# Will this change to a Trainium2 kernel pass its check?

The kernel runs 3 model parts in a row (gemma270, modernb, openelm) on the 8 cores of one Trainium2 chip. It is written with Tile and Bass and kept as a source tree under src/, which a build step joins into one file. The check builds it, runs it in the instruction-level simulator with the race detector on, and compares the outputs with a reference. The source before the change passes.

## The change

~~~diff
--- a/src/modernb/attend.py
+++ b/src/modernb/attend.py
@@ -22,10 +22,9 @@
         if a >= len(self.score_banks):
             pe.wait_ge(self.sem["exp"], a - len(self.score_banks) + 1)
         out = self.score_banks[a % len(self.score_banks)][:, 0:512]
-        for part in range(2):
-            pick = core.tile(f"m.keys{part}")[:, :, a, :].rearrange("p r (j i) -> p j r i", i=16)
-            pe.matmul(out[:, cols(part, 256)], core.tile("m.q")[:, a].rearrange("p s n -> p (s n)"), pick, start=part == 0, stop=False, skip_group_check=True)
-        pe.matmul(out, core.tile("ident")[:], core.tile("m.mask")[:], start=False, stop=True, skip_group_check=True).then_inc(self.sem["scores"], 1)
+        pick = core.tile("m.keys")[:, :, a, :].rearrange("p r (j i) -> p j r i", i=16)
+        pe.matmul(out, core.tile("m.q")[:, a].rearrange("p s n -> p (s n)"), pick, start=True, stop=False)
+        pe.matmul(out, core.tile("ident")[:], core.tile("m.mask")[:], start=False, stop=True).then_inc(self.sem["scores"], 1)
     def top(self, a):
         v = self.core.nc.vector
         v.wait_ge(self.sem["scores"], a + 1)
@@ -67,7 +66,7 @@
             pe.wait_ge(self.sem["act_out"], a - 1)
             pe.wait_ge(self.sem["dve_out"], a - 1)
         for j in range(KEY_TILES):
-            done = pe.matmul(self.mix_banks[a % 2][:, 0:P], self.core.tile(f"m.vals{j // 2}")[:, j % 2, cols(a)], self.pt[a % 2][:, j, :], start=j == 0, stop=j == KEY_TILES - 1)
+            done = pe.matmul(self.mix_banks[a % 2][:, 0:P], self.core.tile("m.vals")[:, j, cols(a)], self.pt[a % 2][:, j, :], start=j == 0, stop=j == KEY_TILES - 1)
         done.then_inc(self.sem["mixed"], 1)
     def out(self, a, half):
         nc, rows = self.core.nc, slice(64 * half, 64 * half + 64)
@@ -76,7 +75,7 @@
         op(self.core.tile("m.mix")[rows, a, :], self.mix_banks[a % 2][rows, rows]).then_inc(self.sem[sem], 1)
     def run(self):
         core, sem = self.core, self.sem
-        tiles = [core.tile(t) for t in ("m.q", "m.keys0", "m.keys1", "m.mask", "m.vals0", "m.vals1", "m.mix", "ident")]
+        tiles = [core.tile(t) for t in ("m.q", "m.keys", "m.mask", "m.vals", "m.mix", "ident")]
         done = {(sem[k], PAIRS // 2 if k.endswith("copy") else PAIRS): [] for k in SIGNALS}
         work = [*self.score_banks, *self.turn_banks, *self.mix_banks, *self.p, *self.pt, self.tops, self.totals, self.invs]
         done[(sem["act_out"], PAIRS)] = done[(sem["dve_out"], PAIRS)] = tiles + work
--- a/src/modernb/config.py
+++ b/src/modernb/config.py
@@ -1,5 +1,4 @@
 TOKENS = 64
-HALF = 32
 DIM = 768
 DIM_TILES = 6
 PAIRS = 6
--- a/src/modernb/plan.py
+++ b/src/modernb/plan.py
@@ -1,10 +1,10 @@
 from src.common.arena import Buf
 from src.common.hw import BF16, F32, I32
 from src.common.stream import rows_of
-from src.modernb.config import DIM_TILES, HALF, HIDDEN_TILES, TOKENS
+from src.modernb.config import DIM_TILES, HIDDEN_TILES, TOKENS
 def buffers():
     n = TOKENS
-    b = [
+    return [
         Buf("m.turn_rows", [2, 4, 32], BF16, "late", "late", parts=n),
         Buf("m.turn_raw", [2, 32], BF16, "load", "late", parts=n),
         Buf("m.cos", [n], F32, "late", "m.qkv"),
@@ -15,23 +15,18 @@
         Buf("m.x", [DIM_TILES, n], BF16, "g1.postA", "m.out"),
         Buf("m.x1", [DIM_TILES, n], F32, "m.out", "m.ffn"),
         Buf("m.xb", [DIM_TILES, n], BF16, "m.out", "m.out"),
-        Buf("m.h", [DIM_TILES, n], BF16, "g1.postA", "m.qkv"),
-        Buf("m.q", [DIM_TILES, 2, n], BF16, "g1.postA", "m.att"),
+        Buf("m.h", [DIM_TILES, n], BF16, "m.qkv", "m.qkv"),
+        Buf("m.k", [DIM_TILES, n], BF16, "m.qkv", "m.att"),
+        Buf("m.v", [768], BF16, "m.qkv", "m.att", parts=n),
+        Buf("m.q", [DIM_TILES, 2, n], BF16, "m.qkv", "m.att"),
+        Buf("m.keys", [8, DIM_TILES, n], BF16, "g1.ffnB", "m.att"),
+        Buf("m.vals", [4, 768], BF16, "g1.ffnB", "m.att"),
         Buf("m.mix", [DIM_TILES, n], BF16, "m.att", "m.out"),
         Buf("m.h2", [DIM_TILES, n], BF16, "m.out", "m.ffn"),
         Buf("m.hid", [HIDDEN_TILES, n], BF16, "m.ffn", "m.ffn"),
         Buf("m.y", [DIM_TILES, n], BF16, "m.ffn", "end"),
         Buf("m.y_rows", [768], BF16, "m.ffn", "end", parts=n),
     ]
-    for part in range(2):
-        first = "m.qkv" if part else "g1.postA"
-        b += [
-            Buf(f"m.k{part}", [DIM_TILES, HALF], BF16, first, "m.att"),
-            Buf(f"m.v{part}", [768], BF16, first, "m.att", parts=HALF),
-            Buf(f"m.keys{part}", [8, DIM_TILES, HALF], BF16, "g1.attB", "m.att"),
-            Buf(f"m.vals{part}", [2, 768], BF16, "g1.attB", "m.att"),
-        ]
-    return b
 def weights(ins):
     w = lambda name: ins[f"modernb_{name}"][:, :]
     return [
--- a/src/modernb/qkv.py
+++ b/src/modernb/qkv.py
@@ -4,51 +4,48 @@
 from src.common.hw import ACT, ALU, BF16, F32, P
 from src.common.matmul import chain, cols, project
 from src.common.order import as_written
-from src.modernb.config import DIM_TILES, G_A, HALF, TOKENS
+from src.modernb.config import DIM_TILES, G_A, TOKENS
 from src.modernb.norm import layer_norm
-def cut_of(part):
-    return slice(part * HALF, (part + 1) * HALF)
-def exchange(core, part):
-    return Exchange(core, [core.tile(f"m.{t}{part}") for t in ("keys", "vals")], 2)
+def exchange(core):
+    return Exchange(core, [core.tile("m.keys"), core.tile("m.vals")], 2)
 def take(core, g, engine):
     last = min(g.first + g.size, 2 * TOKENS)
     src = core.tile("g.x" + g.tag)[:, :, 0 : last - g.first].rearrange("p k (i s) -> p k i s", s=2)[:, :, :, 1]
     dst = core.tile("m.x")[:, :, g.first // 2 : last // 2]
     engine.tensor_copy(dst[:, 0:5, :], src)
     engine.tensor_copy(dst[:, 5, :], src[:, 0, :])
-def turned(core, banks, weight, h, part, scale):
+def turned(core, banks, weight, h, scale):
     nc = core.nc
-    shape = [P, DIM_TILES, HALF]
-    ps = view(core.arena.bank(banks[0], [DIM_TILES * HALF]), DIM_TILES, HALF)
+    shape = [P, DIM_TILES, TOKENS]
+    ps = view(core.arena.bank(banks[0], [DIM_TILES * TOKENS]), DIM_TILES, TOKENS)
     for o in range(DIM_TILES):
         project(core, ps[:, o, :], weight, cols(o), h, DIM_TILES)
     x = core.tmp("m_raw", shape, BF16)
     nc.scalar.activation(x[:], ps, ACT.Copy, scale=scale)
     a, b = core.tmp("work_a", shape, F32), core.tmp("work_b", shape, F32)
-    spread = lambda t: core.tile(t)[:, cut_of(part)].unsqueeze(1).to_broadcast(shape)
+    spread = lambda t: core.tile(t)[:].unsqueeze(1).to_broadcast(shape)
     nc.vector.tensor_tensor(a[:], x[:], spread("m.cos"), ALU.mult)
     ps, done = rope.rotated(core, banks[1], x[:].rearrange("p k n -> p (k n)"))
-    nc.vector.tensor_tensor(b[:], ps.rearrange("p (k n) -> p k n", n=HALF), spread("m.sin"), ALU.mult)
+    nc.vector.tensor_tensor(b[:], ps.rearrange("p (k n) -> p k n", n=TOKENS), spread("m.sin"), ALU.mult)
     return a, b, done
-def keys_values(core, part, ex, banks, gap):
+def keys_values(core, ex, banks):
     nc, w = core.nc, core.stream
-    x, h = (core.tile(t)[:, :, cut_of(part)] for t in ("m.x", "m.h"))
-    k, v, keys, vals = (core.tile(f"m.{t}{part}") for t in ("k", "v", "keys", "vals"))
+    x, h, k, v, keys, vals = (core.tile("m." + t) for t in ("x", "h", "k", "v", "keys", "vals"))
     with as_written(core, "PE"):
-        layer_norm(core, h, x, x, G_A, banks[0:2], gap)
-        a, b, _ = turned(core, banks[1:3], w["m.w_k"], h, part, 1.0)
+        layer_norm(core, h[:], x[:], x[:], G_A, banks[0:2])
+        a, b, _ = turned(core, banks[1:3], w["m.w_k"], h, 1.0)
         nc.vector.tensor_tensor(k[:], a[:], b[:], ALU.add)
         ex.gather(keys[:].rearrange("p r k n -> p r (k n)"), k[:].rearrange("p k n -> p (k n)"), "R p f -> S p R f", keys)
         for half in range(2):
             ps, out = core.arena.bank(banks[half], [384]), slice(384 * half, 384 * half + 384)
-            chain(core, ps[0:HALF, 0:384], [(h[:, d, :], w["m.w_v"][:, d, out]) for d in range(DIM_TILES)])
-            nc.scalar.copy(v[:, out], ps[0:HALF, 0:384])
+            chain(core, ps[0:TOKENS, 0:384], [(h[:, d, :], w["m.w_v"][:, d, out]) for d in range(DIM_TILES)])
+            nc.scalar.copy(v[:, out], ps[0:TOKENS, 0:384])
         ex.gather(vals[:], v[:], "R (j i) e -> S (R i) j e", vals, i=16)
-def queries(core, part, banks):
+def queries(core, banks):
     with as_written(core, "PE"):
-        a, b, matmul = turned(core, banks, core.stream["m.w_q"], core.tile("m.h")[:, :, cut_of(part)], part, 0.125)
+        a, b, matmul = turned(core, banks, core.stream["m.w_q"], core.tile("m.h"), 0.125)
     for head in range(2):
         rows = slice(64 * head, 64 * head + 64)
-        done = core.nc.vector.tensor_tensor(core.tile("m.q")[rows, :, head, cut_of(part)], a[rows], b[rows], ALU.add)
+        done = core.nc.vector.tensor_tensor(core.tile("m.q")[rows, :, head, :], a[rows], b[rows], ALU.add)
     return matmul, done
 
--- a/src/schedule.py
+++ b/src/schedule.py
@@ -110,15 +110,11 @@
         g_attend.attend(core, 1, B)
         m_qkv.take(core, A, core.nc.gpsimd)
         core.nc.gpsimd.memset(core.tile("m.q")[:], 0.0)
-        ex = m_qkv.exchange(core, 0)
-        m_qkv.keys_values(core, 0, ex, (3, 3, 3), gap=0)
-        ex.close()
         g_project.project_out(core, 1, B)
-        _, done = m_qkv.queries(core, 0, (3, 3))
         g_output.send(core, A, (3, 3))
-    ex = m_qkv.exchange(core, 1)
+    ex = m_qkv.exchange(core)
     core.stream.release("g1.w_o")
-    ffn = Ffn(core, 1, B, [done])
+    ffn = Ffn(core, 1, B)
     core.stream.release(*g_plan.gated_weights(1))
     with behind(core, *ffn.end):
         ffn.add()
@@ -127,15 +123,15 @@
 def modernb(core, ex):
     weights = o_plan.weights(core.ins)
     core.stream.queue(weights[:1])
-    m_qkv.keys_values(core, 1, ex, (6, 5, 4), gap=1600)
+    m_qkv.keys_values(core, ex, (6, 5, 4))
     ex.close()
-    last = m_qkv.queries(core, 1, (6, 5))
+    last = m_qkv.queries(core, (6, 5))
     core.stream.release("m.w_k", "m.w_v", "m.w_q")
     with behind(core, *last):
         for n in range(5):
             o_cache.key_columns(core, n)
     core.stream.release("o.k_past")
-    core.stream.hold(core.tile("m.keys1"), core.tile("m.vals1"))
+    core.stream.hold(core.tile("m.keys"), core.tile("m.vals"))
     core.stream.queue([*weights[1:3], *o_plan.cache(core)[1:], *weights[3:]])
     m_attend.attend(core)
     m_project.project_out(core)
~~~

## Review

The diff merges the two-part key and value exchange of modernb into one, whose keys_values call stands after the gated block Ffn(1, B) in src/schedule.py. How does src/schedule.py order the phases around lines 110 to 127?

~~~text
$ cat -n src/schedule.py | sed -n '76,150p'
76	        g_load.mask(core)
77	    with behind(core, *last, sent):
78	        late_gains(core)
79	        late_tables(core)
80	    return second_layer(core, *first_layer(core))
81	def first_layer(core):
82	    g_attend.attend(core, 0, A)
83	    g_project.project_out(core, 0, A)
84	    ffn = Ffn(core, 0, A)
85	    with behind(core, *ffn.end):
86	        ffn.add(warm=False)
87	        g_attend.attend(core, 0, B)
88	    ex = g_qkv.exchange(core, 1)
89	    g_qkv.tables(core, 1)
90	    g_qkv.keys_values(core, 1, A, ex, gap=0)
91	    g_project.project_out(core, 0, B)
92	    core.stream.release("g0.w_o")
93	    _, turned = g_qkv.queries(core, 1, A)
94	    ffn = Ffn(core, 0, B, [turned])
95	    core.stream.release(*g_plan.gated_weights(0))
96	    return ffn, ex
97	def second_layer(core, before, ex):
98	    with behind(core, *before.end):
99	        before.add(warm=False)
100	        g_attend.attend(core, 1, A)
101	    g_qkv.keys_values(core, 1, B, ex, gap=0)
102	    ex.close()
103	    g_project.project_out(core, 1, A, warm=False)
104	    core.stream.hold(core.tile("g1.keysB"), core.tile("g1.valsB"))
105	    _, turned = g_qkv.queries(core, 1, B)
106	    core.stream.release("g1.w_k", "g1.w_v", "g1.w_q")
107	    ffn = Ffn(core, 1, A, [turned])
108	    with behind(core, *ffn.end):
109	        ffn.add(warm=False)
110	        g_attend.attend(core, 1, B)
111	        m_qkv.take(core, A, core.nc.gpsimd)
112	        core.nc.gpsimd.memset(core.tile("m.q")[:], 0.0)
113	        ex = m_qkv.exchange(core, 0)
114	        m_qkv.keys_values(core, 0, ex, (3, 3, 3), gap=0)
115	        ex.close()
116	        g_project.project_out(core, 1, B)
117	        _, done = m_qkv.queries(core, 0, (3, 3))
118	        g_output.send(core, A, (3, 3))
119	    ex = m_qkv.exchange(core, 1)
120	    core.stream.release("g1.w_o")
121	    ffn = Ffn(core, 1, B, [done])
122	    core.stream.release(*g_plan.gated_weights(1))
123	    with behind(core, *ffn.end):
124	        ffn.add()
125	        m_qkv.take(core, B, core.nc.vector)
126	    return ex
127	def modernb(core, ex):
128	    weights = o_plan.weights(core.ins)
129	    core.stream.queue(weights[:1])
130	    m_qkv.keys_values(core, 1, ex, (6, 5, 4), gap=1600)
131	    ex.close()
132	    last = m_qkv.queries(core, 1, (6, 5))
133	    core.stream.release("m.w_k", "m.w_v", "m.w_q")
134	    with behind(core, *last):
135	        for n in range(5):
136	            o_cache.key_columns(core, n)
137	    core.stream.release("o.k_past")
138	    core.stream.hold(core.tile("m.keys1"), core.tile("m.vals1"))
139	    core.stream.queue([*weights[1:3], *o_plan.cache(core)[1:], *weights[3:]])
140	    m_attend.attend(core)
141	    m_project.project_out(core)
142	    g_output.send(core, B, (5, 6))
143	    core.stream.release("m.w_o")
144	    o_cache.value_rows(core)
145	    core.stream.release("o.v_past")
146	    m_ffn.ffn(core)
147	    core.stream.release("m.w_gate", "m.w_up", "m.w_down")
148	def openelm(core):
149	    o_qkv.take(core)
150	    values = o_qkv.values(core, o_qkv.qkv(core))
~~~

Lines 111-112 stay in second_layer, so m.q is still cleared there, while the plan now starts m.q at m.qkv; keys_values now runs after Ffn(1, B), while the exchange is still opened ahead of it. From Buf in the plan.py hunk: how does src/common/arena.py place buffers by first and last phase, and does it order or refuse a use outside the span?

~~~text
$ cat -n src/common/arena.py | sed -n '1,80p'
1	from src.common.hw import BANK_BYTES, BANK_F32, BF16, F32, P, width
2	SBUF_BYTES = 207 * 1024
3	SCRATCH_BYTES = 27 * 1024 + 512
4	class Buf:
5	    def __init__(self, name, shape, dtype, first, last, parts=P):
6	        self.name, self.shape, self.dtype, self.first, self.last, self.parts = name, list(shape), dtype, first, last, parts
7	        size = width(dtype)
8	        for n in shape:
9	            size *= n
10	        self.bytes = -(-size // 32) * 32
11	        self.offset = None
12	def lay_out(bufs, stages):
13	    order = {s: i for i, s in enumerate(stages)}
14	    top, done = 0, []
15	    for b in sorted(bufs, key=lambda b: -b.bytes):
16	        lo, hi = order[b.first], order[b.last]
17	        assert lo <= hi, b.name
18	        near = sorted((d for d in done if order[d.first] <= hi and order[d.last] >= lo), key=lambda d: d.offset)
19	        at = 0
20	        for d in near:
21	            if at + b.bytes <= d.offset:
22	                break
23	            at = max(at, d.offset + d.bytes)
24	        b.offset = at
25	        done.append(b)
26	        top = max(top, at + b.bytes)
27	    return top
28	class Arena:
29	    def __init__(self, tc, stack, bufs, stages):
30	        self.bufs = {b.name: b for b in bufs}
31	        assert len(self.bufs) == len(bufs)
32	        self.fixed = lay_out(bufs, stages)
33	        self.ring_bytes = (SBUF_BYTES - SCRATCH_BYTES - self.fixed) // 64 * 64
34	        assert self.ring_bytes > 0
35	        self.sbuf = stack.enter_context(tc.sbuf_pool(name="arena", bufs=1))
36	        self.psum = stack.enter_context(tc.psum_pool(name="banks", bufs=1))
37	        self.at = 0
38	        self.count = 0
39	        self.tiles = {}
40	    def tile(self, name):
41	        if name not in self.tiles:
42	            b = self.bufs[name]
43	            self.tiles[name] = self.sbuf.tile([b.parts, *b.shape], b.dtype, name=f"a_{b.name}", tag=f"a_{b.name}", offset=b.offset)
44	        return self.tiles[name]
45	    def chunk(self, name, shape, dtype=BF16, parts=P):
46	        at, self.at = self.last_chunk = self.next_chunk(shape, dtype)
47	        return self.sbuf.tile([parts, *shape], dtype, name=f"w_{name}", tag=f"w_{name}", offset=self.fixed + at)
48	    def next_chunk(self, shape, dtype=BF16):
49	        size = width(dtype)
50	        for n in shape:
51	            size *= n
52	        size = -(-size // 64) * 64
53	        at = self.at if self.at + size <= self.ring_bytes else 0
54	        return at, at + size
55	    def bank(self, first, shape, dtype=F32, parts=P):
56	        size = width(dtype)
57	        for n in shape:
58	            size *= n
59	        banks = -(-size // BANK_BYTES)
60	        assert first + banks <= 8
61	        self.count += 1
62	        whole = self.psum.tile([P, banks * BANK_F32 * 4 // width(dtype)], dtype, name=f"b{first}_{self.count}", tag=f"b{first}_{self.count}", offset=first * BANK_BYTES)
63	        return whole
64	def view(tile, *dims, parts=P, start=0):
65	    n = 1
66	    for d in dims:
67	        n *= d
68	    flat = tile[0:parts, start : start + n]
69	    if len(dims) == 1:
70	        return flat
71	    names = "abcd"[: len(dims)]
72	    return flat.rearrange(f"p ({' '.join(names)}) -> p {' '.join(names)}", **dict(zip(names, dims)))
~~~

Placement in lay_out, lines 12-27, goes by size and phase span, and tile (40-44) opens a buffer at first use whatever its phase: m.q, cleared at src/schedule.py:112 ahead of m.qkv, may share bytes with a live tile. Hazards: those bytes, the gather counts, PSUM banks. Which Bufs with which spans exist in src?

~~~text
$ grep -rnE 'Buf\(|STAGES|stages' src
src/modernb/plan.py:8:        Buf("m.turn_rows", [2, 4, 32], BF16, "late", "late", parts=n),
src/modernb/plan.py:9:        Buf("m.turn_raw", [2, 32], BF16, "load", "late", parts=n),
src/modernb/plan.py:10:        Buf("m.cos", [n], F32, "late", "m.qkv"),
src/modernb/plan.py:11:        Buf("m.sin", [n], F32, "late", "m.qkv"),
src/modernb/plan.py:12:        Buf("m.key_pos", [512], I32, "late", "late"),
src/modernb/plan.py:13:        Buf("m.gap", [512], F32, "late", "late"),
src/modernb/plan.py:14:        Buf("m.mask", [512], BF16, "late", "m.att"),
src/modernb/plan.py:15:        Buf("m.x", [DIM_TILES, n], BF16, "g1.postA", "m.out"),
src/modernb/plan.py:16:        Buf("m.x1", [DIM_TILES, n], F32, "m.out", "m.ffn"),
src/modernb/plan.py:17:        Buf("m.xb", [DIM_TILES, n], BF16, "m.out", "m.out"),
src/modernb/plan.py:18:        Buf("m.h", [DIM_TILES, n], BF16, "g1.postA", "m.qkv"),
src/modernb/plan.py:19:        Buf("m.q", [DIM_TILES, 2, n], BF16, "g1.postA", "m.att"),
src/modernb/plan.py:20:        Buf("m.mix", [DIM_TILES, n], BF16, "m.att", "m.out"),
src/modernb/plan.py:21:        Buf("m.h2", [DIM_TILES, n], BF16, "m.out", "m.ffn"),
src/modernb/plan.py:22:        Buf("m.hid", [HIDDEN_TILES, n], BF16, "m.ffn", "m.ffn"),
src/modernb/plan.py:23:        Buf("m.y", [DIM_TILES, n], BF16, "m.ffn", "end"),
src/modernb/plan.py:24:        Buf("m.y_rows", [768], BF16, "m.ffn", "end", parts=n),
src/modernb/plan.py:29:            Buf(f"m.k{part}", [DIM_TILES, HALF], BF16, first, "m.att"),
src/modernb/plan.py:30:            Buf(f"m.v{part}", [768], BF16, first, "m.att", parts=HALF),
src/modernb/plan.py:31:            Buf(f"m.keys{part}", [8, DIM_TILES, HALF], BF16, "g1.attB", "m.att"),
src/modernb/plan.py:32:            Buf(f"m.vals{part}", [2, 768], BF16, "g1.attB", "m.att"),
src/schedule.py:11:STAGES = ["load"] + g_plan.STAGES[:2] + ["late"] + g_plan.STAGES[2:]
src/schedule.py:12:STAGES += ["o.cache", "m.qkv", "m.att", "m.out", "m.ffn", "o.qkv", "o.att", "o.out", "o.ffn", "end"]
src/schedule.py:15:        Buf("tables", [132], F32, "load", "late"),
src/schedule.py:16:        Buf("gain_rows", [128], BF16, "load", "load", parts=18),
src/schedule.py:17:        Buf("gain_rows2", [128], BF16, "load", "late", parts=70),
src/schedule.py:18:        Buf("gains", [88], F32, "load", "end"),
src/schedule.py:19:        Buf("ident", [128], BF16, "load", "end"),
src/schedule.py:20:        Buf("ones", [128], BF16, "load", "end"),
src/schedule.py:21:        Buf("zeros", [512], BF16, "load", "end"),
src/schedule.py:22:        Buf("head_ones", [128], BF16, "load", "end"),
src/schedule.py:23:        Buf("turn", [128], BF16, "late", "end"),
src/schedule.py:24:        Buf("owner", [4], BF16, "late", "end"),
src/schedule.py:25:        Buf("mine", [8], F32, "load", "end"),
src/schedule.py:26:        Buf("where", [2], F32, "load", "late"),
src/schedule.py:27:        Buf("eps", [8], F32, "load", "end"),
src/schedule.py:162:    arena = Arena(tc, stack, buffers(), STAGES)
src/common/arena.py:12:def lay_out(bufs, stages):
src/common/arena.py:13:    order = {s: i for i, s in enumerate(stages)}
src/common/arena.py:29:    def __init__(self, tc, stack, bufs, stages):
(87 lines in all)
~~~

The grep gave the modernb and common Bufs and that src/schedule.py:11-12 builds STAGES from g_plan.STAGES with o.cache just ahead of m.qkv, but its list was cut short of 87 lines. From g_plan (src/gemma270/plan.py): which stages and gated Bufs lie beside m.q?

~~~text
$ cat -n src/gemma270/plan.py | sed -n '1,64p'
1	from src.common.arena import Buf
2	from src.common.hw import BF16, F32, I32
3	from src.common.stream import rows_of
4	from src.gemma270.config import A, DIM_TILES, GROUPS, HIDDEN_TILES, LAYERS, TOKENS
5	STAGES = ["g0.preA", "g0.preB", "g0.attA", "g0.outA", "g0.ffnA", "g0.attB", "g0.postA", "g1.preA", "g0.outB", "g0.ffnB"]
6	STAGES += ["g1.attA", "g1.preB", "g1.outA", "g1.ffnA", "g1.attB", "g1.postA", "g1.outB", "g1.send", "g1.ffnB", "g1.postB"]
7	def buffers():
8	    n = TOKENS
9	    b = [
10	        Buf("g.x_rows", [2, 640], BF16, "load", "load", parts=80),
11	        Buf("g.turn_rows", [2, 2, 128], BF16, "load", "load", parts=80),
12	        Buf("g.cos", [n], F32, "load", "g1.preA"),
13	        Buf("g.sin", [n], F32, "load", "g1.preA"),
14	        Buf("g.key_pos", [256], I32, "load", "g0.preB"),
15	        Buf("g.mask", [256], BF16, "g0.preB", "g1.attB"),
16	    ]
17	    for g in GROUPS:
18	        b.append(Buf("g.x" + g.tag, [DIM_TILES, g.size], F32, "load", "g1.send" if g is A else "m.out"))
19	        first = "g1.send" if g is A else "m.out"
20	        b.append(Buf("g.y" + g.tag, [DIM_TILES, g.size], BF16, first, first))
21	        b.append(Buf("g.y_rows" + g.tag, [2, 640], BF16, first, "end", parts=g.size // 2))
22	    for i in range(LAYERS):
23	        for kind in ("qc", "qs", "kc", "ks"):
24	            b.append(Buf(f"g{i}.{kind}", [2, n], F32, f"g{i}.preA" if i == 0 else "g0.postA", f"g{i}.preB"))
25	        for g in GROUPS:
26	            s, t, m = f"g{i}.", g.tag, g.size
27	            early = "load" if i == 0 else "g0.ffnA"
28	            end = "attB" if g is A else "ffnB"
29	            b += [
30	                Buf(s + "h" + t, [DIM_TILES, m], BF16, s + "pre" + t, s + "pre" + ("B" if i == 0 else t)),
31	                Buf(s + "k" + t, [2, m], BF16, s + "pre" + t, s + "att" + t),
32	                Buf(s + "v" + t, [256], BF16, s + "pre" + t, s + "att" + t, parts=m),
33	                Buf(s + "q" + t, [2, g.blocks, 4, 32], BF16, s + "pre" + t, s + "att" + t),
34	                Buf(s + "qsq" + t, [2, g.blocks, 4, 32], BF16, s + "pre" + t, s + "att" + t),
35	                Buf(s + "rq" + t, [g.blocks], F32, s + "att" + t, s + "att" + t),
36	                Buf(s + "keys" + t, [8, 2, m], BF16, early, s + "attB"),
37	                Buf(s + "vals" + t, [g.key_tiles, 256], BF16, early, s + "attB"),
38	                Buf(s + "mix" + t, [2, 4, m], BF16, s + "att" + t, s + "out" + t),
39	                Buf(s + "h2" + t, [DIM_TILES, m], BF16, s + "out" + t, s + end),
40	                Buf(s + "r2" + t, [m], F32, s + "out" + t, s + end),
41	                Buf(s + "eps2" + t, [m], F32, s + "out" + t, f"g{i}.postA" if g is A else "g1.postB" if i else "g1.preB"),
42	                Buf(s + "hid" + t, [HIDDEN_TILES, m], BF16, s + "ffn" + t, s + end),
43	            ]
44	    return b
45	def weights(ins, i):
46	    w = lambda name: ins[f"gemma270_{name}"][i]
47	    s = f"g{i}."
48	    loads = [
49	        (s + "w_k", rows_of(w("w_k"), 5), [5, 256]),
50	        (s + "w_v", rows_of(w("w_v"), 5), [5, 256]),
51	        (s + "w_q", rows_of(w("w_q"), 5), [5, 1024]),
52	        (s + "w_o", rows_of(w("w_o"), 8), [8, 640]),
53	    ]
54	    for c in range(4):
55	        cols = slice(512 * c, 512 * c + 512)
56	        loads.append((f"{s}w_gate{c}", rows_of(w("w_gate")[:, cols], 5), [5, 512]))
57	        loads.append((f"{s}w_up{c}", rows_of(w("w_up")[:, cols], 5), [5, 512]))
58	        loads.append((f"{s}w_down{c}", rows_of(w("w_down")[cols, :], 4), [4, 640]))
59	    return loads
60	def gated_weights(i):
61	    return [f"g{i}.w_{kind}{c}" for c in range(4) for kind in ("gate", "up", "down")]
~~~

The remaining Bufs lie outside the printed list. From the spans that end at m.qkv or cross it: which openelm buffers of the plan are live in m.qkv and m.att?

~~~text
$ grep -rnE 'Buf\(' src/openelm
src/openelm/plan.py:8:        Buf("o.keys", [COUPLES, PAST + 1], BF16, "o.cache", "o.att"),
src/openelm/plan.py:9:        Buf("o.vals", [COUPLES, 8, 128], BF16, "m.out", "o.att", parts=120),
src/openelm/plan.py:10:        Buf("o.x", [6, SEQS], F32, "o.qkv", "o.out"),
src/openelm/plan.py:11:        Buf("o.h", [DIM_TILES, SEQS], BF16, "o.qkv", "o.qkv"),
src/openelm/plan.py:12:        Buf("o.qk", [8, SEQS], BF16, "o.qkv", "o.att"),
src/openelm/plan.py:13:        Buf("o.q", [COUPLES * ROWS], BF16, "o.qkv", "o.att"),
src/openelm/plan.py:14:        Buf("o.v", [256], BF16, "o.qkv", "o.att", parts=SEQS),
src/openelm/plan.py:15:        Buf("o.p", [PAST + 1], BF16, "o.att", "o.att", parts=ROWS),
src/openelm/plan.py:16:        Buf("o.pt", [8, ROWS], BF16, "o.att", "o.att", parts=120),
src/openelm/plan.py:17:        Buf("o.pt_new", [ROWS], BF16, "o.att", "o.att", parts=SEQS),
src/openelm/plan.py:18:        Buf("o.mix_x", [4, SEQS], BF16, "o.att", "o.out"),
src/openelm/plan.py:19:        Buf("o.mix_y", [4, SEQS], BF16, "o.att", "o.out", parts=64),
src/openelm/plan.py:20:        Buf("o.x2", [DIM_TILES * SEQS], F32, "o.out", "o.ffn"),
src/openelm/plan.py:21:        Buf("o.h2", [DIM_TILES * SEQS], BF16, "o.out", "o.ffn"),
src/openelm/plan.py:22:        Buf("o.x2_own", [DIM_TILES * ALL_SEQS], F32, "o.out", "o.ffn"),
src/openelm/plan.py:23:        Buf("o.h2_all", [8, DIM_TILES * SEQS], BF16, "o.out", "o.ffn"),
src/openelm/plan.py:24:        Buf("o.hid", [4, ALL_SEQS], BF16, "o.ffn", "o.ffn"),
src/openelm/plan.py:25:        Buf("o.part", [DIM_TILES * ALL_SEQS], BF16, "o.ffn", "end"),
src/openelm/plan.py:26:        Buf("o.parts", [8, DIM_TILES * ALL_SEQS], BF16, "o.out", "end"),
src/openelm/plan.py:27:        Buf("o.y", [DIM_TILES, ALL_SEQS], BF16, "end", "end"),
src/openelm/plan.py:28:        Buf("o.y_rows", [1536], BF16, "end", "end", parts=ALL_SEQS),
~~~

Printed: STAGES place g1.ffnB and g1.postB after g1.attB; the gated h2B, hidB, xB and eps2B end at or after g1.ffnB; o.keys starts at o.cache. Offsets need the sizes. Which values do DIM_TILES, HIDDEN_TILES, TOKENS, PAST, COUPLES and groups A and B have in the config files behind plan.py's import lines?

~~~text
$ grep -rnE '^(TOKENS|HALF|DIM|DIM_TILES|HIDDEN_TILES|GROUPS|LAYERS|A|B|A, B|PAST|COUPLES|KEY_TILES|PAIRS|SEQS|ROWS|ALL_SEQS)\b.*=|self\.(first|size|tag|blocks|key_tiles)\b.*=|Group\(|namedtuple' src
src/modernb/config.py:1:TOKENS = 64
src/modernb/config.py:2:HALF = 32
src/modernb/config.py:3:DIM = 768
src/modernb/config.py:4:DIM_TILES = 6
src/modernb/config.py:5:PAIRS = 6
src/modernb/config.py:6:HIDDEN_TILES = 9
src/modernb/config.py:7:KEY_TILES = 4
src/common/arena.py:6:        self.name, self.shape, self.dtype, self.first, self.last, self.parts = name, list(shape), dtype, first, last, parts
src/gemma270/config.py:1:LAYERS = 2
src/gemma270/config.py:2:DIM_TILES = 5
src/gemma270/config.py:3:DIM = 640
src/gemma270/config.py:6:HIDDEN_TILES = 16
src/gemma270/config.py:8:TOKENS = 160
src/gemma270/config.py:11:        self.tag, self.first, self.size = tag, first, size
src/gemma270/config.py:13:        self.blocks = size // 32
src/gemma270/config.py:15:        self.key_tiles = size // 16
src/gemma270/config.py:19:A = Group("A", 0, 64, 4, scores=(4, 5), turn=(0, 1), mix=6, out=3, sums=3, queries=(6,))
src/gemma270/config.py:20:B = Group("B", 64, 96, 2, scores=(4, 5, 6, 7), turn=(0, 1), mix=2, out=2, sums=1, queries=(6, 2))
src/gemma270/config.py:21:GROUPS = (A, B)
src/openelm/config.py:1:SEQS = 3
src/openelm/config.py:2:DIM = 1536
src/openelm/config.py:3:DIM_TILES = 12
src/openelm/config.py:7:PAST = 960
src/openelm/config.py:10:COUPLES = 5
src/openelm/config.py:11:ROWS = 36
src/openelm/config.py:13:ALL_SEQS = 24
src/openelm/cache.py:4:PAIRS = [((c, 0), (c, 1)) for c in range(3)] + [((0, 2), (1, 2)), ((2, 2),)]
~~~

The sizes are printed. By arena.py:15-25 m.keys lies at 0-6144, o.keys at 10240-19872, m.v at 6144-7680 and m.q at 7680-9216; g1.hidB (16*96*2 = 3072, stage g1.ffnB) goes above m.keys to 6144-9216, over cleared m.q. What does Tile do when a tile opens over an overlapping offset?

~~~text
$ grep -rnE 'overlap|[Dd]eadlock|released|use.after|stale' docs
(library or docs, not printed)
~~~

That search did not show what Tile does on overlap, but docs/SKILL.md lines 167 and 169 point to programming-models/02-tile.md for pool.tile with offset and for waits and deadlocks. How does that page treat a tile placed over another tile's bytes that is used again afterwards?

~~~text
$ grep -rnE 'offset=|evict|[Rr]eleas|Deadlock' docs/programming-models/02-tile.md
grep: docs/programming-models/02-tile.md: No such file or directory
~~~

That path does not exist, so the question stays open; the earlier docs results name pages below docs/trainium-docs. How does the Tile page below docs/trainium-docs/programming-models describe a tile opened at an offset over an older tile's bytes, and an older tile used again after that?

~~~text
$ grep -rnE 'offset=|offset.*(tile|pool)|[Oo]verlap.*tile|[Rr]eleas.*tile|Deadlock detected' docs/trainium-docs/programming-models/02-tile.md
(library or docs, not printed)
~~~

The Tile page, line 48, says that a tile's first write waits for the last use of tiles written earlier on its bytes. If g1.hidB is first written after the m.q memset, it waits for the later uses of m.q. Where is the hid tile of the gated block written, and where is the rest of m.q's use?

~~~text
$ grep -rnE 'hid\b|class Ffn|def (add|__init__|behind|attend)|m\.q"|\.x" \+|tile\("m\.(x|q|h)"|def tile|priority|manual_schedule' src
src/main.py:10:def tile_stack_gemma270_modernb_openelm_kernel(tc, ins, outs):
src/modernb/project.py:7:    nc, x, x1, xb = core.nc, core.tile("m.x"), core.tile("m.x1"), core.tile("m.xb")
src/modernb/plan.py:19:        Buf("m.q", [DIM_TILES, 2, n], BF16, "g1.postA", "m.att"),
src/modernb/plan.py:22:        Buf("m.hid", [HIDDEN_TILES, n], BF16, "m.ffn", "m.ffn"),
src/modernb/ffn.py:10:    h, hid = core.tile("m.h2"), core.tile("m.hid")
src/modernb/ffn.py:18:        downs = [[(acc[:, o, :], down[:, f, cols(o)], hid[:, f, :]) for o in range(DIM_TILES)] for f in tiles]
src/modernb/ffn.py:20:    end = core.gated.run("m.ffn", steps, TOKENS, RING, hid, ACT.Gelu_apprx_tanh, [h, bank])
src/modernb/attend.py:9:    def __init__(self, core):
src/modernb/attend.py:27:            pe.matmul(out[:, cols(part, 256)], core.tile("m.q")[:, a].rearrange("p s n -> p (s n)"), pick, start=part == 0, stop=False, skip_group_check=True)
src/modernb/attend.py:79:        tiles = [core.tile(t) for t in ("m.q", "m.keys0", "m.keys1", "m.mask", "m.vals0", "m.vals1", "m.mix", "ident")]
src/modernb/attend.py:98:def attend(core):
src/modernb/qkv.py:15:    src = core.tile("g.x" + g.tag)[:, :, 0 : last - g.first].rearrange("p k (i s) -> p k i s", s=2)[:, :, :, 1]
src/modernb/qkv.py:16:    dst = core.tile("m.x")[:, :, g.first // 2 : last // 2]
src/modernb/qkv.py:49:        a, b, matmul = turned(core, banks, core.stream["m.w_q"], core.tile("m.h")[:, :, cut_of(part)], part, 0.125)
src/modernb/qkv.py:52:        done = core.nc.vector.tensor_tensor(core.tile("m.q")[rows, :, head, cut_of(part)], a[rows], b[rows], ALU.add)
src/schedule.py:112:        core.nc.gpsimd.memset(core.tile("m.q")[:], 0.0)
src/common/acttable.py:4:    def __init__(self, core):
src/common/warm.py:6:    def __init__(self, core):
src/common/arena.py:5:    def __init__(self, name, shape, dtype, first, last, parts=P):
src/common/arena.py:29:    def __init__(self, tc, stack, bufs, stages):
src/common/arena.py:40:    def tile(self, name):
src/common/core.py:5:    def __init__(self, tc, ins, outs, arena, scratch):
src/common/core.py:13:    def tile(self, name):
src/common/gated.py:5:    def __init__(self, tiles, projections, weights, downs, down_weights):
src/common/gated.py:12:    def __init__(self, core):
src/common/gated.py:15:    def run(self, name, steps, n, banks, hid, func, uses, r=None, behind=()):
src/common/gated.py:29:            self.multiply(steps, views, gates, acts, hid, r)
src/common/gated.py:31:            done.setdefault((self.down, len(steps)), []).extend([hid, *uses])
src/common/gated.py:76:    def multiply(self, steps, views, gates, acts, hid, r):
src/common/gated.py:91:                    op = v.tensor_tensor(hid[0:m, f : f + cut.stop - cut.start, :], acts[(t - 1) % 2][0:m, cut, :], views[t - 1][1][0:m, cut, :], ALU.mult)
src/common/stream.py:4:    def __init__(self, core):
src/common/order.py:12:    return core.tc.manual_schedule(engines={names[e] for e in engines})
src/common/order.py:14:def behind(core, *earlier):
src/common/exchange.py:4:    def __init__(self, core, outs, sems):
src/gemma270/config.py:10:    def __init__(self, tag, first, size, hidden_step, **banks):
src/gemma270/output.py:8:    nc.gpsimd.tensor_copy(y[:], core.tile("g.x" + g.tag)[:])
src/gemma270/project.py:11:def add_normed(core, g, ps, sums, last, first_gain, plus=None, warm=True):
src/gemma270/project.py:12:    n, x, v = g.size, core.tile("g.x" + g.tag), core.nc.vector
src/gemma270/plan.py:18:        b.append(Buf("g.x" + g.tag, [DIM_TILES, g.size], F32, "load", "g1.send" if g is A else "m.out"))
src/gemma270/plan.py:42:                Buf(s + "hid" + t, [HIDDEN_TILES, m], BF16, s + "ffn" + t, s + end),
(56 lines in all)
~~~

The hid tile is passed to run in src/common/gated.py, line 15, is written at line 91 and listed in done at line 31; the m.q writes of queries are at src/modernb/qkv.py:52. Does gated.py open a section whose tiles Tile orders as a whole, and what makes its first hid write wait?

~~~text
$ cat -n src/common/gated.py | sed -n '12,91p'
12	    def __init__(self, core):
13	        self.core = core
14	        self.full, self.scaled, self.active, self.hidden, self.down = (core.tc.alloc_semaphore(f"gated_{k}") for k in ("full", "scaled", "active", "hidden", "down"))
15	    def run(self, name, steps, n, banks, hid, func, uses, r=None, behind=()):
16	        core, nc = self.core, self.core.nc
17	        most = max(len(s.tiles) for s in steps)
18	        ring = [core.arena.bank(b, [most * 2 * n]) for b in banks]
19	        acts = [core.tmp("act", [P, most, n], BF16) for _ in range(2)]
20	        gates = [core.tmp("gate", [P, most, n], F32) for _ in range(2)] if r is not None else []
21	        done = {(self.full, len(steps)): [], (self.active, len(steps)): []}
22	        if gates:
23	            done[(self.scaled, len(steps))] = []
24	        with core.tc.tile_critical(name=name, done=done) as section:
25	            core.act.enter(section, func)
26	            views = [[self.view(ring[t % len(ring)], s, n, j) for j in range(2)] for t, s in enumerate(steps)]
27	            self.project(steps, views, len(ring), done)
28	            self.activate(steps, views, gates, acts, func, r is not None)
29	            self.multiply(steps, views, gates, acts, hid, r)
30	            done[(self.hidden, len(steps))] = [*ring, *acts, *gates]
31	            done.setdefault((self.down, len(steps)), []).extend([hid, *uses])
32	        after(core, section, *behind)
33	        anchors = [nc.tensor.nop(), nc.vector.nop(), nc.scalar.nop()]
34	        for x in anchors:
35	            after(core, x, section)
36	        return anchors
37	    def view(self, bank, step, n, j):
38	        k = len(step.tiles)
39	        return bank[:, 0 : k * 2 * n].rearrange("p (f j n) -> p f j n", f=k, j=2)[:, :, j, :]
40	    def project(self, steps, views, ring, done):
41	        pe = self.core.nc.tensor
42	        for t, s in enumerate(steps):
43	            if t >= ring:
44	                pe.wait_ge(self.hidden, t - ring + 1)
45	            for f, (_, m) in enumerate(s.tiles):
46	                for j in range(2):
47	                    pairs = s.projections[f][j]
48	                    for i, (lhsT, rhs) in enumerate(pairs):
49	                        mm = pe.matmul(views[t][j][0:m, f, :], lhsT, rhs, start=i == 0, stop=i == len(pairs) - 1)
50	            mm.then_inc(self.full, 1)
51	            done.setdefault((self.full, t + 1), []).extend(s.weights)
52	            if t >= LAG:
53	                self.lower(steps, t - LAG, done)
54	        for t in range(max(0, len(steps) - LAG), len(steps)):
55	            self.lower(steps, t, done)
56	    def lower(self, steps, t, done):
57	        pe = self.core.nc.tensor
58	        pe.wait_ge(self.hidden, t + 1)
59	        s, end = steps[t], t == len(steps) - 1
60	        for f, triples in enumerate(s.downs):
61	            for o, (out, lhsT, rhs) in enumerate(triples):
62	                first, stop = t == 0 and f == 0 and o == 0, end and f == len(s.downs) - 1
63	                mm = pe.matmul(out, lhsT, rhs, start=first, stop=stop, skip_group_check=True)
64	        mm.then_inc(self.down, 1)
65	        done.setdefault((self.down, t + 1), []).extend(s.down_weights)
66	    def activate(self, steps, views, gates, acts, func, scaled):
67	        act = self.core.nc.scalar
68	        for t, s in enumerate(steps):
69	            act.wait_ge(self.scaled if scaled else self.full, t + 1)
70	            if t >= 2:
71	                act.wait_ge(self.hidden, t - 1)
72	            for cut, m in s.groups():
73	                src = gates[t % 2] if scaled else views[t][0]
74	                op = act.activation(acts[t % 2][0:m, cut, :], src[0:m, cut, :], func)
75	            op.then_inc(self.active, 1)
76	    def multiply(self, steps, views, gates, acts, hid, r):
77	        v = self.core.nc.vector
78	        for t in range(len(steps) + 1):
79	            if r is not None and t < len(steps):
80	                s = steps[t]
81	                v.wait_ge(self.full, t + 1)
82	                if t >= 2:
83	                    v.wait_ge(self.active, t - 1)
84	                k, n = len(s.tiles), views[t][0].shape[2]
85	                v.tensor_tensor(gates[t % 2][:, 0:k, :], views[t][0], r[:].unsqueeze(1).to_broadcast([P, k, n]), ALU.mult).then_inc(self.scaled, 1)
86	            if t:
87	                s = steps[t - 1]
88	                v.wait_ge(self.active, t)
89	                for cut, m in s.groups():
90	                    f = s.tiles[cut.start][0]
91	                    op = v.tensor_tensor(hid[0:m, f : f + cut.stop - cut.start, :], acts[(t - 1) % 2][0:m, cut, :], views[t - 1][1][0:m, cut, :], ALU.mult)
~~~

gated.py:24-31 runs the block as one tile_critical section, writes hid at line 91 and ends it with the down count; nothing read there ties it to m.q except bytes. Left to settle: does Ffn in src/gemma270 pass the hid tile of plan.py:42 there, and does add write g.x, which take copies into m.x for keys_values?

~~~text
$ grep -rnE 'hid|Ffn|gated\.|"h2"|self\.end|add_normed|def |g\.x|scalar_tensor_tensor|tensor_tensor\(x' src/gemma270
src/gemma270/config.py:10:    def __init__(self, tag, first, size, hidden_step, **banks):
src/gemma270/config.py:16:        self.hidden_step = hidden_step
src/gemma270/config.py:25:def gain_row(ins, name, first, count):
src/gemma270/config.py:27:def early_gains(ins):
src/gemma270/config.py:29:def late_gains(ins):
src/gemma270/output.py:5:def send(core, g, banks):
src/gemma270/output.py:8:    nc.gpsimd.tensor_copy(y[:], core.tile("g.x" + g.tag)[:])
src/gemma270/project.py:6:def output_bank(core, g):
src/gemma270/project.py:11:def add_normed(core, g, ps, sums, last, first_gain, plus=None, warm=True):
src/gemma270/project.py:12:    n, x, v = g.size, core.tile("g.x" + g.tag), core.nc.vector
src/gemma270/project.py:22:    v.tensor_tensor(x[:], x[:], z[:], ALU.add)
src/gemma270/project.py:23:def project_out(core, i, g, warm=True):
src/gemma270/project.py:29:    add_normed(core, g, ps, sums, last, G_A2 + 5 * i, warm=warm)
src/gemma270/project.py:30:    x, h, r, plus = (core.tile(t + g.tag) for t in ("g.x", s + "h2", s + "r2", s + "eps2"))
src/gemma270/plan.py:7:def buffers():
src/gemma270/plan.py:10:        Buf("g.x_rows", [2, 640], BF16, "load", "load", parts=80),
src/gemma270/plan.py:18:        b.append(Buf("g.x" + g.tag, [DIM_TILES, g.size], F32, "load", "g1.send" if g is A else "m.out"))
src/gemma270/plan.py:39:                Buf(s + "h2" + t, [DIM_TILES, m], BF16, s + "out" + t, s + end),
src/gemma270/plan.py:42:                Buf(s + "hid" + t, [HIDDEN_TILES, m], BF16, s + "ffn" + t, s + end),
src/gemma270/plan.py:45:def weights(ins, i):
src/gemma270/plan.py:60:def gated_weights(i):
src/gemma270/ffn.py:5:from src.gemma270.project import add_normed, output_bank
src/gemma270/ffn.py:6:class Ffn:
src/gemma270/ffn.py:7:    def __init__(self, core, i, g, behind=()):
src/gemma270/ffn.py:10:        s, step = f"g{i}.", g.hidden_step
src/gemma270/ffn.py:11:        h, hid, r = (core.tile(s + t + g.tag) for t in ("h2", "hid", "r2"))
src/gemma270/ffn.py:12:        steps = [self.step(range(t, t + step), h, hid) for t in range(0, HIDDEN_TILES, step)]
src/gemma270/ffn.py:13:        self.end = core.gated.run(f"{s}ffn{g.tag}", steps, g.size, HIDDEN_BANKS, hid, ACT.Gelu_apprx_tanh, [h, r, self.bank], r, behind)
src/gemma270/ffn.py:14:    def step(self, tiles, h, hid):
src/gemma270/ffn.py:18:        downs = [[(self.acc[:, o, :], down[:, f % 4, cols(o)], hid[:, f, :]) for o in range(DIM_TILES)] for f in tiles]
src/gemma270/ffn.py:20:    def add(self, **how):
src/gemma270/ffn.py:22:        add_normed(self.core, self.g, self.acc, self.sums, self.end[0], G_M2 + 5 * self.i, plus, **how)
src/gemma270/attend.py:8:def key_tile(j):
src/gemma270/attend.py:10:def scores(core, i, g, b):
src/gemma270/attend.py:29:def mix(core, i, g, b, p):
src/gemma270/attend.py:52:def attend(core, i, g):
src/gemma270/load.py:5:def loads(core):
src/gemma270/load.py:8:    x = core.tile("g.x_rows"), [((rows,), own("x"))]
src/gemma270/load.py:11:def x_to_columns(core):
src/gemma270/load.py:12:    rows = core.tile("g.x_rows")
(50 lines in all)
~~~

The last lines answer both: ffn.py:11-13 passes the hid tile to gated.run, and ffn.py:20-22 with project.py:22 adds the block's result to g.x, which take reads. The bytes and the dependencies now form a ring. PSUM banks, gather counts and ring space stayed unread and open. Does the check end in a deadlock?

## Verdict

1. The change starts m.q at m.qkv instead of g1.postA and m.keys and m.vals at g1.ffnB, but src/schedule.py:112 still clears m.q before Ffn(1, B) at line 121.
2. Before, m.q's span covered g1.ffnB, so lay_out (arena.py:18) kept g1.hidB (stage g1.ffnB, plan.py:42) off its bytes.
3. Now, largest first: o.vals 0-10240, o.keys 10240-19872, m.keys 0-6144 and m.vals 19872-26016. g1.hidB, 16*96*2 = 3072, lies at 6144-9216. m.v (6*128*2 = 1536) lies at 6144-7680 and m.q (6*2*64*2 = 1536) at 7680-9216, inside g1.hidB.
4. By the Tile page, line 48, the first write of g1.hidB (gated.py:91) waits for the last use of m.q, which was written earlier. Its uses after the memset lie in queries (qkv.py:52) and in the scores (attend.py:27).
5. Those need m.h, normed from m.x. take(B) at schedule.py:125 fills m.x from g.xB, which add (ffn.py:20-22, project.py:22) updates with the result of the section that writes g1.hidB. The section waits for its own descendants, so this risk weighs most and fires as a cycle.
6. g1.keysB (6144-9216, until g1.attB) also lies under m.q, but its reader attend(1, B) at line 110 comes first.
7. Open, not read: gather counts, PSUM banks of turned, weight ring space. They likely matter less than the cycle.

Forecast: deadlock.

## The check

~~~text
tile_stack_gemma270_modernb_openelm.py: 44 modules, 1645 lines
E   concourse.bass_interp.DeadlockException: Deadlock detected!
E   Tile act_4116 (needed by I-5734, InstRemoteWaitInc from src/common/gated.py:24) is waiting for a slot of tag 'act' (without tag= or offset=, a tile's tag is its name) of pool 'scratch' (bufs=2); all of that tag's slots are held by act_2964, act_2965.
E   Tile a_g1.hidB_2960 (needed by I-5633, InstRemoteWaitInc from src/common/gated.py:24) is waiting for a slot of tag 'a_g1.hidB' (without tag= or offset=, a tile's tag is its name) of pool 'arena' (bufs=1); live tiles on the bytes of that tag's free slots: a_m.q_2684.
E   Tile a_m.hid_4111 (needed by I-5729, InstRemoteWaitInc from src/common/gated.py:24) is waiting for a slot of tag 'a_m.hid' (without tag= or offset=, a tile's tag is its name) of pool 'arena' (bufs=1); live tiles on the bytes of that tag's free slots: a_g.xB_269.
E   Tile w_o.k_past_3306 (needed by I-5650, InstRemoteWaitInc from src/common/stream.py:21) is waiting for a slot of tag 'w_o.k_past' (without tag= or offset=, a tile's tag is its name) of pool 'arena' (bufs=1); live tiles on the bytes of that tag's free slots: w_g1.w_gate0_464, w_g1.w_up0_469.
E   Tile w_o.w_q_3342 (needed by I-5655, InstRemoteWaitInc from src/common/stream.py:21) is waiting for a slot of tag 'w_o.w_q' (without tag= or offset=, a tile's tag is its name) of pool 'arena' (bufs=1); live tiles on the bytes of that tag's free slots: w_g1.w_down0_474, w_g1.w_gate1_479, w_g1.w_up0_469, w_g1.w_up1_484.
E   Tile w_o.w_k_3588 (needed by I-5662, InstRemoteWaitInc from src/common/stream.py:21) is waiting for a slot of tag 'w_o.w_k' (without tag= or offset=, a tile's tag is its name) of pool 'arena' (bufs=1); live tiles on the bytes of that tag's free slots: w_g1.w_down1_489, w_g1.w_up1_484.
E   Tile w_o.w_v_3594 (needed by I-5667, InstRemoteWaitInc from src/common/stream.py:21) is waiting for a slot of tag 'w_o.w_v' (without tag= or offset=, a tile's tag is its name) of pool 'arena' (bufs=1); live tiles on the bytes of that tag's free slots: w_g1.w_gate2_617.
E   Tile w_o.v_past_3599 (needed by I-5672, InstRemoteWaitInc from src/common/stream.py:21) is waiting for a slot of tag 'w_o.v_past' (without tag= or offset=, a tile's tag is its name) of pool 'arena' (bufs=1); live tiles on the bytes of that tag's free slots: w_g1.w_down2_627, w_g1.w_gate2_617, w_g1.w_up2_622.
E   Tile w_o.w_ox_3606 (needed by I-5677, InstRemoteWaitInc from src/common/stream.py:21) is waiting for a slot of tag 'w_o.w_ox' (without tag= or offset=, a tile's tag is its name) of pool 'arena' (bufs=1); live tiles on the bytes of that tag's free slots: w_g1.w_down2_627, w_g1.w_down3_1870, w_g1.w_gate3_1461, w_g1.w_up3_1466.
E   Tile w_o.w_oy_3616 (needed by I-5682, InstRemoteWaitInc from src/common/stream.py:21) is waiting for a slot of tag 'w_o.w_oy' (without tag= or offset=, a tile's tag is its name) of pool 'arena' (bufs=1); live tiles on the bytes of that tag's free slots: w_g1.w_down3_1870, w_m.w_k_1875.
E   Tile w_o.w_gate_3623 (needed by I-5687, InstRemoteWaitInc from src/common/stream.py:21) is waiting for a slot of tag 'w_o.w_gate' (without tag= or offset=, a tile's tag is its name) of pool 'arena' (bufs=1); live tiles on the bytes of that tag's free slots: w_m.w_k_1875, w_m.w_v_1880.
E   Tile w_o.w_up_4096 (needed by I-5720, InstRemoteWaitInc from src/common/stream.py:21) is waiting for a slot of tag 'w_o.w_up' (without tag= or offset=, a tile's tag is its name) of pool 'arena' (bufs=1); live tiles on the bytes of that tag's free slots: w_m.w_o_1890, w_m.w_q_1885.
E   Tile w_o.w_down_4317 (needed by I-5744, InstRemoteWaitInc from src/common/stream.py:21) is waiting for a slot of tag 'w_o.w_down' (without tag= or offset=, a tile's tag is its name) of pool 'arena' (bufs=1); live tiles on the bytes of that tag's free slots: w_m.w_gate_1895, w_m.w_o_1890.
E   Tile b3_151_4113 (needed by I-5731, InstRemoteWaitInc from src/common/gated.py:24) is waiting for a slot of tag 'b3_151' (without tag= or offset=, a tile's tag is its name) of pool 'banks' (bufs=1); live tiles on the bytes of that tag's free slots: b3_140_3633.
E   Tile b0_135_3628 (needed by I-5698, InstRemoteWaitInc from src/modernb/attend.py:84) is waiting for a slot of tag 'b0_135' (without tag= or offset=, a tile's tag is its name) of pool 'banks' (bufs=1); live tiles on the bytes of that tag's free slots: b0_114_2961.
E   Tile b2_137_3630 (needed by I-5700, InstRemoteWaitInc from src/modernb/attend.py:84) is waiting for a slot of tag 'b2_137' (without tag= or offset=, a tile's tag is its name) of pool 'banks' (bufs=1); live tiles on the bytes of that tag's free slots: b2_113_2959.
E   If the tiles on a line above must be live at the same time, raise bufs= for their tag or give some of them another tag.
E   If tiles on the same bytes must be live at the same time, give one of them other bytes, for example with offset= or a larger ring window.
Core 0 deadlocked waiting for tile slot act_4116 (space=SB, bytes=65536, tag=Some("act_scratch_101")) in I-5734
Core 0 deadlocked waiting for tile slot a_g1.hidB_2960 (space=SB, bytes=393216, tag=Some("a_g1.hidB_arena_95")) in I-5633
Core 0 deadlocked waiting for tile slot a_m.hid_4111 (space=SB, bytes=147456, tag=Some("a_m.hid_arena_95")) in I-5729
Core 0 deadlocked waiting for tile slot w_o.k_past_3306 (space=SB, bytes=1179648, tag=Some("w_o.k_past_arena_95")) in I-5650
Core 0 deadlocked waiting for tile slot w_o.w_q_3342 (space=SB, bytes=2359296, tag=Some("w_o.w_q_arena_95")) in I-5655
Core 0 deadlocked waiting for tile slot w_o.w_k_3588 (space=SB, bytes=589824, tag=Some("w_o.w_k_arena_95")) in I-5662
Core 0 deadlocked waiting for tile slot w_o.w_v_3594 (space=SB, bytes=589824, tag=Some("w_o.w_v_arena_95")) in I-5667
Core 0 deadlocked waiting for tile slot w_o.v_past_3599 (space=SB, bytes=1179648, tag=Some("w_o.v_past_arena_95")) in I-5672
Core 0 deadlocked waiting for tile slot w_o.w_ox_3606 (space=SB, bytes=1572864, tag=Some("w_o.w_ox_arena_95")) in I-5677
Core 0 deadlocked waiting for tile slot w_o.w_oy_3616 (space=SB, bytes=1572864, tag=Some("w_o.w_oy_arena_95")) in I-5682
Core 0 deadlocked waiting for tile slot w_o.w_gate_3623 (space=SB, bytes=1376256, tag=Some("w_o.w_gate_arena_95")) in I-5687
Core 0 deadlocked waiting for tile slot w_o.w_up_4096 (space=SB, bytes=1376256, tag=Some("w_o.w_up_arena_95")) in I-5720
Core 0 deadlocked waiting for tile slot w_o.w_down_4317 (space=SB, bytes=1572864, tag=Some("w_o.w_down_arena_95")) in I-5744
Core 0 deadlocked waiting for tile slot b3_151_4113 (space=PSUM, bytes=262144, tag=Some("b3_151_banks_98")) in I-5731
Core 0 deadlocked waiting for tile slot b0_135_3628 (space=PSUM, bytes=262144, tag=Some("b0_135_banks_98")) in I-5698
Core 0 deadlocked waiting for tile slot b2_137_3630 (space=PSUM, bytes=262144, tag=Some("b2_137_banks_98")) in I-5700
(cores stuck: [0]; every core's waits and its program are in check.log)
1 failed
~~~

## Finding the cause

The build stopped in a scheduler deadlock: a_g1.hidB_2960 waits while a_m.q_2684 is live on its bytes. The other waits may follow from that, or the weight ring may add a cycle of its own. In src/common/stream.py, named by the message at line 21, what do queue, hold and release wait for?

~~~text
$ cat -n src/common/stream.py | sed -n '1,70p'
1	RING = 6
2	ROW = 512
3	class Stream:
4	    def __init__(self, core):
5	        self.core = core
6	        self.tiles = {}
7	        self.sems = [core.tc.alloc_semaphore(f"load{i}") for i in range(RING)]
8	        self.count = 0
9	        self.held = []
10	        self.waiting, self.live = [], {}
11	    def aside(self, queue, name, tile, pieces):
12	        sem = self.core.tc.alloc_semaphore(name)
13	        with self.core.tc.tile_critical(name=name, done={(sem, 16 * len(pieces)): [tile]}):
14	            for place, src in pieces:
15	                queue.dma_start(out=tile[place], in_=src).then_inc(sem, 16)
16	    def into(self, tile, pieces):
17	        nc = self.core.nc
18	        pieces = [cut for place, src in pieces for cut in short_rows(tile[place], src)]
19	        sem = self.sems[self.count % RING]
20	        self.count += 1
21	        with self.core.tc.tile_critical(name=f"load{self.count}", done={(sem, 16 * len(pieces)): [tile, *self.held]}):
22	            if self.held:
23	                nc.sync.keepalive_nop([nc.sync.lower_ap(t[:]) for t in self.held])
24	                self.held = []
25	            for dst, src in pieces:
26	                nc.sync.dma_start(out=dst, in_=src).then_inc(sem, 16)
27	    def load(self, name, source, shape, parts=128):
28	        t = self.core.arena.chunk(name, shape, parts=parts)
29	        self.live[name] = self.core.arena.last_chunk
30	        self.into(t, source if isinstance(source, list) else [((slice(0, parts),), source)])
31	        self.tiles[name] = t
32	    def queue(self, loads):
33	        self.waiting += loads
34	        self.pump()
35	    def release(self, *names):
36	        for name in names:
37	            del self.live[name]
38	        self.pump()
39	    def pump(self):
40	        while self.waiting and (len(self.waiting[0]) == 2 or self.free(self.waiting[0][2])):
41	            x = self.waiting.pop(0)
42	            self.into(*x) if len(x) == 2 else self.load(*x)
43	    def free(self, shape):
44	        lo, hi = self.core.arena.next_chunk(shape)
45	        return all(hi <= a or b <= lo for a, b in self.live.values())
46	    def hold(self, *tiles):
47	        self.held += tiles
48	    def __getitem__(self, name):
49	        return self.tiles[name]
50	def short_rows(dst, src):
51	    n = src.shape[-1]
52	    if n < 2 * ROW:
53	        return [(dst, src)]
54	    at = lambda t, c: t[(*[slice(None)] * (len(t.shape) - 1), slice(c, min(c + ROW, n)))]
55	    return [(at(dst, c), at(src, c)) for c in range(0, n, ROW)]
56	def rows_of(ap, tiles):
57	    return ap.rearrange("(k p) n -> p k n", k=tiles)
~~~

In stream.py a ring load waits for room: pump at 39-42 emits it once no live chunk lies on its bytes, and held tiles enter the load's section at 21-24, in done= and in a keepalive_nop, so the w_o.* waits likely follow from g1.ffnB. In src/common/order.py, named by the grep: what is ordered by behind, and in what way?

~~~text
$ cat -n src/common/order.py | sed -n '1,40p'
1	from contextlib import ExitStack, contextmanager
2	from concourse import mybir
3	def ins_of(x):
4	    inner = getattr(x, "ins", x)
5	    return x if isinstance(inner, (tuple, list)) else inner
6	def after(core, later, *earlier):
7	    info = mybir.DependencyInfo(mybir.DependencyClass.NoSync, mybir.DependencyReason.DATA)
8	    for e in earlier:
9	        core.tc.add_manual_dep(ins_of(later), ins_of(e).name, info, reason="order set by hand")
10	def as_written(core, *engines):
11	    names = {"PE": mybir.EngineType.PE, "DVE": mybir.EngineType.DVE, "ACT": mybir.EngineType.Activation, "Pool": mybir.EngineType.Pool, "SP": mybir.EngineType.SP}
12	    return core.tc.manual_schedule(engines={names[e] for e in engines})
13	@contextmanager
14	def behind(core, *earlier):
15	    with ExitStack() as stack:
16	        for e in earlier:
17	            stack.enter_context(core.tc.issue_after(ins_of(e)))
18	        yield
~~~

The exchange's opening at src/schedule.py:119 (before the change) now stands ahead of Ffn(1, B). In src/common/exchange.py, which accesses do opening, gather and close put in order?

~~~text
$ cat -n src/common/exchange.py | sed -n '1,60p'
1	from contextlib import ExitStack
2	from src.common.hw import ALL_CORES
3	class Exchange:
4	    def __init__(self, core, outs, sems):
5	        self.stack = ExitStack()
6	        self.cc = self.stack.enter_context(core.tc.collective(replica_groups=ALL_CORES, shared_outs=[o[:] for o in outs], sems=sems))
7	        self.slot = 0
8	    def gather(self, dst, src, pattern, whole, **sizes):
9	        sem = self.cc.sems[self.slot]
10	        self.slot += 1
11	        inc = self.cc.remote_dma_broadcast_einops(dst, src, remote_sem=sem, repeat=pattern, sizes=sizes or None)
12	        self.cc.wait_inc(sem, inc, acquire=[whole[:]])
13	        return self.cc.last_trigger
14	    def close(self):
15	        self.stack.close()
~~~

order.py adds manual dependencies (after), a manual schedule for named engines (as_written) and issue_after for given instructions (behind), and exchange.py opens a collective whose gathers are broadcasts that acquire the whole tile; neither showed which engine triggers them. In lib/concourse/tile.py, which holds collective: on which engine are the triggers?

~~~text
$ grep -rnE 'def collective|def remote_dma_broadcast_einops|def wait_inc|gpsimd.*(collective|trigger|block)|(collective|trigger|block).*(gpsimd|Pool|GpSimd)' lib/concourse/tile.py
(library or docs, not printed)
~~~

The grep pointed to lib/concourse/tile.py lines 605 and 989: the ready signal and the broadcasts are issued on the Pool queue, which gpsimd.memset shares. In the lines there from 596: what orders other Pool instructions with the ready signal and with the triggers of an open block?

~~~text
$ cat -n lib/concourse/tile.py | sed -n '596,660p'
(library or docs, not printed)
~~~

The read lines give the ready signal, the transfers and the remote-wait markers a token for their order on Pool; nothing read there forbids a memset in an open block. This patch moves the m.q memset into modernb. Does the build get past the g1.hidB slot, and do the outputs agree?

The message names a_g1.hidB_2960, needed by the section at src/common/gated.py:24, waiting while a_m.q_2684 is live on its bytes. The changed plan starts m.q at m.qkv, so lay_out lets it share 7680-9216 with g1.hidB (6144-9216, stage g1.ffnB). src/schedule.py still clears m.q in second_layer, ahead of Ffn(1, B). The tile is in use from that memset through the section of m_attend, whose scores read it. The section needs those bytes for hid, while m.q's later writes and reads need m.h, thus m.x, thus take(B), thus g.xB, thus the result of that very section. The line that set it off is the m.q line of src/modernb/plan.py, with the memset left where it was. The other listed tiles likely wait on the same section.

~~~diff
--- a/src/schedule.py
+++ b/src/schedule.py
@@ -109,7 +109,6 @@
         ffn.add(warm=False)
         g_attend.attend(core, 1, B)
         m_qkv.take(core, A, core.nc.gpsimd)
-        core.nc.gpsimd.memset(core.tile("m.q")[:], 0.0)
         g_project.project_out(core, 1, B)
         g_output.send(core, A, (3, 3))
     ex = m_qkv.exchange(core)
@@ -123,6 +122,7 @@
 def modernb(core, ex):
     weights = o_plan.weights(core.ins)
     core.stream.queue(weights[:1])
+    core.nc.gpsimd.memset(core.tile("m.q")[:], 0.0)
     m_qkv.keys_values(core, ex, (6, 5, 4))
     ex.close()
     last = m_qkv.queries(core, (6, 5))
~~~

With the memset in modernb, m.q opens after g1.hidB, waits for its last use and no longer stands in its way, so the cycle should be gone. The layout is unchanged. The build likely completes and the outputs likely agree with the reference; a second fault in the parts not read remains possible.

~~~text
tile_stack_gemma270_modernb_openelm.py: 44 modules, 1645 lines
Relative error of output 0 in the simulator: 5.274e-03
Relative error of output 1 in the simulator: 6.055e-03
Relative error of output 2 in the simulator: 6.588e-03
1 passed
~~~

The fix was run again with one part left out at a time (lines of the changed kernel):
- src/schedule.py:112: needed; without it: E   concourse.bass_interp.DeadlockException: Deadlock detected!
- src/schedule.py:126: needed; without it: E   concourse.bass_interp.WorkerFailure: Worker process crashed during simulation: 1 (exit code 1), 2 (exit code 1), 3 (exit code 1), 4 (exit code 1), 5 (exit code 1), 6 (exit code 1), 7 (exit code 1)

## Why

In src/modernb/plan.py the change starts m.q at m.qkv, after the span of g1.hidB (g1.ffnB), so lay_out in src/common/arena.py could place both on shared bytes. src/schedule.py:112 still cleared m.q before Ffn(1, B). The build's message shows g1.hidB, needed by the section at src/common/gated.py:24, waiting while m.q is live on its bytes; m.q's later uses depend, through m.h, m.x and g.xB, on that section's result. Moving the memset into modernb passed; with the one at line 112 put back, DeadlockException returned. The runs do not isolate the other listed waits.

To carry away: here the build failed when m.q shared bytes with g1.hidB and was cleared before that tile's section but used after it, and held when their plan spans overlapped or the clear came after the section.

Read before the verdict: src/schedule.py:76-150, src/common/arena.py:1-80, src/gemma270/plan.py:1-64, src/common/gated.py:12-91.
